# Will this change to a Trainium2 kernel pass its check?

The kernel runs 3 model parts in a row (ditl, santa, persimmon) on the 8 cores of one Trainium2 chip. It is written with Tile and Bass and kept as a source tree under src/, which a build step joins into one file. The check builds it, runs it in the instruction-level simulator with the race detector on, and compares the outputs with a reference. The source before the change passes.

## The change

~~~diff
--- a/src/ditl/ffn.py
+++ b/src/ditl/ffn.py
@@ -1,14 +1,16 @@
-from src.common import bias
+from src.common import bias, norm
 from src.common.section import section
 from src.common.types import ACT
 from src.ditl import out
 from src.santa import fold
+def hidden(m):
+    return [getattr(m, f"hid{i}") for i in range(4)]
 def up(env, m):
     nc, a = env.nc, env.arena
     with section(env, "a_up") as s:
         freed = []
         for j in range(8):
-            ps, w = a.bank(4 + j % 4), env.stream.get(f"a_up{j}")
+            ps, w, hid = a.bank(4 + j % 4), env.stream.get(f"a_up{j}"), hidden(m)[j // 2]
             if j >= 4:
                 nc.tensor.wait_ge(s.act.sem, freed[j - 4])
             for i in range(4):
@@ -18,25 +20,31 @@
             s.free(s.pe, w)
             for i in range(4):
                 n = 4 * j + i
-                s.act.up(nc.scalar.activation(m.hid[:, n, :], ps[:, i * 128 : (i + 1) * 128], ACT.Gelu_apprx_tanh, bias=m.bmod[:, 48 + n : 49 + n]))
+                s.act.up(nc.scalar.activation(hid[:, n % 8, :], ps[:, i * 128 : (i + 1) * 128], ACT.Gelu_apprx_tanh, bias=m.bmod[:, 48 + n : 49 + n]))
             freed.append(s.act.n)
-        s.free(s.pe, m.h2, *a.banks(4, 5, 6, 7))
-        s.free(s.act, m.hid, m.bmod, *a.banks(4, 5, 6, 7))
+            if j >= 4:
+                s.free(s.act, *a.banks(4 + j % 4))
+            if j % 2:
+                s.free(s.act, hid)
+        s.free(s.pe, m.h2)
+        s.free(s.act, m.bmod)
 def down(env, m):
-    nc, a, c = env.nc, env.arena, env.consts
+    nc, a, c, work = env.nc, env.arena, env.consts, env.santa.work
     fold.weights(env, env.santa)
     with section(env, "a_down", 1) as s:
-        for nb in range(2):
-            bias.start(nc, a.bank(nb), c.ones, m.brow, 1, slice(nb * 512, (nb + 1) * 512))
-        for k in range(32):
-            w = env.stream.get(f"a_down{k // 4}")
-            for nb in range(2):
-                last = nc.tensor.matmul(a.bank(nb), m.hid[:, k, :], w[:, k % 4, nb * 512 : (nb + 1) * 512], start=False, stop=k == 31)
-            if k % 4 == 3:
+        for i, cols in enumerate(out.PARTS):
+            bank = a.bank(i)[:, 0 : cols.stop - cols.start]
+            bias.start(nc, bank, c.ones, m.brow, 1, cols)
+            for k in range(32):
+                w = env.stream.get(f"a_down{k // 4}")
+                last = nc.tensor.matmul(bank, hidden(m)[k // 8][:, k % 8, :], w[:, k % 4, cols], start=False, stop=k == 31)
+                if cols is out.PARTS[-1] and k % 4 == 3:
+                    s.pe.up(last)
+                    s.free(s.pe, w)
+            if cols is not out.PARTS[-1]:
                 s.pe.up(last)
-                s.free(s.pe, w)
-        for nb in range(2):
-            out.residual(env, m, s, m.y, m.x1, nb, a.bank(nb), m.gate1)
-        s.free(s.pe, m.hid, m.brow, c.ones, *a.banks(0, 1))
-        s.free(s.dve, m.tmp, m.x1, m.gate1, m.y, *a.banks(0, 1))
+            out.residual(env, m, s, m.y, m.x1, cols, bank, m.gate1)
+            norm.stats(nc, s, m.y[:, cols], work, i)
+        s.free(s.pe, *hidden(m), m.brow, c.ones)
+        s.free(s.dve, m.tmp, m.x1, m.gate1, m.y, work, *a.banks(0, 2))
 
--- a/src/ditl/layer.py
+++ b/src/ditl/layer.py
@@ -19,6 +19,7 @@
     for name in ("b_mod", "b_up"):
         pack.load(nc.sync, name, env.ins["ditl_" + name])
     bias.load(nc.sync, m.brow, [env.ins[name][:] for name in ("ditl_b_o", "ditl_b_down")])
+    mod.load_gates(env, m)
     return pack
 def attention_half(env):
     nc, tc = env.nc, env.tc
@@ -38,16 +39,15 @@
         qkv.fold(env, m, 1)
         pack.turn(nc, env.arena.bank(7), c.ident)
         pack.out(nc, m.bmod[:], "b_mod", "b_up")
+        consts.build_sums(env)
         warm.up(env, 6, 5)
         qkv.first(env, m)
         attention.early(env, m)
-        consts.build_sums(env)
         qkv.second(env, m)
         env.stream.hold()
         weights.mod(env, 1)
         weights.out(env)
         weights.up(env, range(0, 8))
-        mod.load_gates(env, m)
         attention.run(env, m)
         exchange.gather(cc, 3, m.z1[:], m.part1[:], "R i f -> S R (i f)")
         for g, mix in enumerate((m.mix0, m.mix1)):
--- a/src/ditl/ln.py
+++ b/src/ditl/ln.py
@@ -22,7 +22,7 @@
         s.free(s.pool, m.work, c.minus_half)
 def second(env, m, s, idle):
     nc, c = env.nc, env.consts
-    ready = norm.normalise(nc, s, m.xn[:], norm.chunks(m.x1), m.work, 2, cfg.EPS, c.minus_half, idle=idle)
+    ready = norm.normalise(nc, s, m.xn[:], norm.chunks(m.x1), m.work, 3, cfg.EPS, c.minus_half, idle=idle)
     banks = norm.places(env, 2, 8)
     a, b = norm.turn(nc, s, banks, [m.xn[:, k * 128 : (k + 1) * 128] for k in range(8)], c.ident[:], ready)
     nc.vector.wait_ge(s.pe.sem, a)
--- a/src/ditl/out.py
+++ b/src/ditl/out.py
@@ -2,8 +2,9 @@
 from src.common.section import section
 from src.common.types import ADD, MUL
 from src.ditl import ln
-def residual(env, m, s, out, x, nb, bank, gate):
-    nc, cols = env.nc, slice(nb * 512, nb * 512 + 512)
+PARTS = (slice(0, 512), slice(512, 768), slice(768, 1024))
+def residual(env, m, s, out, x, cols, bank, gate):
+    nc = env.nc
     nc.vector.wait_ge(s.pe.sem, s.pe.n)
     n = s.dve.up(nc.vector.tensor_tensor(out=m.tmp[:, cols], in0=bank, in1=gate[:, cols], op=MUL))
     nc.vector.wait_ge(s.dve.sem, n)
@@ -14,18 +15,18 @@
     nc, a, c = env.nc, env.arena, env.consts
     ws = [env.stream.get(f"a_o{j}") for j in range(2)]
     with section(env, "a_out", 1) as s:
-        for nb in range(2):
-            cols = slice(nb * 512, (nb + 1) * 512)
-            bias.start(nc, a.bank(nb), c.ones, m.brow, 0, cols)
+        for i, cols in enumerate(PARTS):
+            bank = a.bank((0, 1, 6)[i])[:, 0 : cols.stop - cols.start]
+            bias.start(nc, bank, c.ones, m.brow, 0, cols)
             for r in range(8):
-                last = nc.tensor.matmul(a.bank(nb), m.mixes[:, r].rearrange("p g i -> p (g i)"), ws[r // 4][:, r % 4, cols], start=False, stop=r == 7)
+                last = nc.tensor.matmul(bank, m.mixes[:, r].rearrange("p g i -> p (g i)"), ws[r // 4][:, r % 4, cols], start=False, stop=r == 7)
             s.pe.up(last)
-            if nb == 0:
+            if i == 0:
                 env.stream.go(nc.tensor)
-            residual(env, m, s, m.x1, m.x, nb, a.bank(nb), m.gate0)
-            norm.stats(nc, s, m.x1[:, cols], m.work, nb)
-        s.free(s.pe, *ws, m.mixes, m.brow, c.ones, *a.banks(0))
-        s.free(s.dve, m.tmp, m.x, m.x1, m.gate0, m.work, *a.banks(0))
+            residual(env, m, s, m.x1, m.x, cols, bank, m.gate0)
+            norm.stats(nc, s, m.x1[:, cols], m.work, i)
+        s.free(s.pe, *ws, m.mixes, m.brow, c.ones)
+        s.free(s.dve, m.tmp, m.x, m.x1, m.gate0, m.work, *a.banks(0, 6))
 def norm_second(env, m):
     c, a = env.consts, env.arena
     with section(env, "a_ln2", 1) as s:
--- a/src/ditl/plan.py
+++ b/src/ditl/plan.py
@@ -19,7 +19,7 @@
     "pt": ([128, 2, 8, 512], BF16, A + 12 * KB),
     "xs0": ([128, 8, 8, 64], BF16, A + 12 * KB),
     "xs1": ([128, 8, 8, 64], BF16, A + 20 * KB),
-    "hid": ([128, 32, 128], BF16, A + 28 * KB),
+    **{f"hid{i}": ([128, 8, 128], BF16, A + (28 + 2 * i) * KB) for i in range(4)},
     "wf": ([128, 3, 8, 128], BF16, A + 28 * KB),
     "xt": ([128, 2, 8, 64], BF16, A + 34 * KB),
     "sh": ([128, 8], BF16, A + 36 * KB),
--- a/src/santa/attention.py
+++ b/src/santa/attention.py
@@ -1,5 +1,6 @@
 from src.common.section import section
 from src.common.types import ACT, AX, BF16, MAX
+from src.santa import qkv
 ITEMS = [(t, h) for t in (5, 4, 3, 2, 1, 0) for h in (0, 1)]
 N = len(ITEMS)
 class Attention:
@@ -7,11 +8,12 @@
         self.env, self.m, self.s, self.nc, self.c = env, m, s, env.nc, env.consts
         zero = [0] * (N + 5)
         self.maxed, self.weighed, self.turned, self.out, self.mixed, self.normed, self.back, self.last = (list(zero) for _ in range(8))
+        self.rest = qkv.Rest(env, m, s)
     def scores(self, i):
         nc, m, s, c, (t, h) = self.nc, self.m, self.s, self.c, ITEMS[i]
         pair, n = self.env.arena.bank(2 * (i % 2), 2), (t + 1) * 128
         q = m.q[:, h, t * 128 : (t + 1) * 128]
-        nc.tensor.wait_ge(s.act.sem, self.weighed[i - 2])
+        nc.tensor.wait_ge(s.act.sem, max(self.weighed[i - 2], self.rest.queries[h] if t < 3 else 0))
         for lo in range(0, n, 512):
             hi, bank = min(lo + 512, n), pair[:, lo // 512, :]
             last = nc.tensor.matmul(bank[:, : hi - lo], q, m.kt[:, lo:hi], start=True, stop=hi < n)
@@ -37,7 +39,9 @@
     def mix(self, i):
         nc, m, s, t = self.nc, self.m, self.s, ITEMS[i][0]
         bank = self.env.arena.bank(6 + i % 2)[:, 0:128]
-        nc.tensor.wait_ge(s.dve.sem, max(self.out[i], self.last[i - 2]))
+        nc.tensor.wait_ge(s.dve.sem, max(self.out[i], self.last[i - 2], self.rest.values if i == 0 else 0))
+        if i == 1:
+            nc.tensor.wait_ge(s.act.sem, self.rest.queries[0])
         for j in range(t + 1):
             last = nc.tensor.matmul(bank, m.pt[:, i % 2, j * 128 : (j + 1) * 128], m.v[:, j, :], start=j == 0, stop=j == t)
         self.mixed[i] = s.pe.up(last)
@@ -62,8 +66,11 @@
             for step, at in ((a.scores, i), (a.turn, i - 2), (a.mix, i - 3), (a.finish, i - 4)):
                 if 0 <= at < N:
                     step(at)
-        everything = env.arena.banks(*range(8))
-        s.free(s.pe, m.q, m.kt, m.v, m.p, m.pt, m.mixq, c.ident, c.causal_t, *everything)
-        s.free(s.dve, m.nm, m.sums, m.rec, m.pt, *everything)
-        s.free(s.act, m.p, m.nm, m.sums, m.rec, m.mixq, *everything)
+            a.rest.step(i)
+        banks = env.arena.banks
+        s.free(s.pe, m.q, m.kt, m.v, m.p, m.pt, m.mixq, c.ident, c.causal_t)
+        s.free(s.dve, m.v, m.sums, m.rec, m.pt, *banks(6, 7))
+        s.free(s.dve, *banks(4, 5), at=a.out[N - 1])
+        s.free(s.act, m.q, *banks(0, 2), at=a.weighed[N - 1])
+        s.free(s.act, m.p, m.nm, m.sums, m.rec, m.mixq)
 
--- a/src/santa/ffn.py
+++ b/src/santa/ffn.py
@@ -3,7 +3,7 @@
 from src.common.types import ACT, ADD
 from src.santa import config as cfg
 def up(env, m, g, part, bias, hold_pool=False):
-    nc, a, h2s, hid = env.nc, env.arena, (m.h2s0, m.h2s1)[g], (m.hid0, m.hid1)[g]
+    nc, a, h2s, hid = env.nc, env.arena, (m.h2s0, m.h2s1)[g], getattr(m, f"hid{g}{part}")
     ws = [env.stream.get(f"b_up{j}") for j in range(4)]
     with section(env, f"b_up{g}{part}", part % 2) as s:
         groups = Groups(env, s, (4, 5))
@@ -12,13 +12,12 @@
                 for k in range(cfg.KT):
                     last = nc.tensor.matmul(bank[:, 0:384], ws[k // 4][:, k % 4, n * 128 : (n + 1) * 128], h2s[:, :, k, :], start=k == 0, stop=k == cfg.KT - 1)
                 return last
-            out = hid[:, n, :].rearrange("p (t s i) -> p s t i", t=3, s=8)
+            out = hid[:, n % 2, :].rearrange("p (t s i) -> p s t i", t=3, s=8)
             gelu = lambda bank: [nc.scalar.activation(out, bank[:, 0:384].rearrange("p (s t i) -> p s t i", s=8, t=3), ACT.Gelu_apprx_tanh, bias=m.cols[:, bias + n : bias + n + 1])]
             groups.run(matmuls, (nc.scalar, s.act, gelu))
             if hold_pool and n == 0:
                 nc.gpsimd.wait_ge(s.pe.sem, s.pe.n)
                 env.stream.go(nc.tensor)
-            s.free(s.pe, a.psum[4 + n % 2])
             s.free(s.act, a.psum[4 + n % 2])
         if g == 0 and part == 3:
             nc.scalar.preload_act_table(ACT.Exp)
@@ -26,7 +25,7 @@
         s.free(s.pe, h2s, *ws)
         s.free(s.act, hid, m.cols)
 def down(env, m, g, nb):
-    nc, a, hid = env.nc, env.arena, (m.hid0, m.hid1)[g]
+    nc, a, hids = env.nc, env.arena, [getattr(m, f"hid{g}{i}") for i in range(4)]
     part = (m.part0, m.part1, m.part2, m.part0)[nb] if g else (m.part0, m.part1)[nb % 2]
     ws = [env.stream.get(f"b_down{j}") for j in range(4)]
     with section(env, f"b_down{g}{nb}", nb % 2) as s:
@@ -34,13 +33,12 @@
         for t in range(3):
             def matmuls(bank):
                 for k in range(cfg.HID):
-                    last = nc.tensor.matmul(bank, hid[:, k, t * 128 : (t + 1) * 128], ws[k // 2][:, k % 2, nb * 512 : (nb + 1) * 512], start=k == 0, stop=k == cfg.HID - 1)
+                    last = nc.tensor.matmul(bank, hids[k // 2][:, k % 2, t * 128 : (t + 1) * 128], ws[k // 2][:, k % 2, nb * 512 : (nb + 1) * 512], start=k == 0, stop=k == cfg.HID - 1)
                 return last
             groups.run(matmuls, (nc.scalar, s.act, lambda bank: [nc.scalar.copy(part[:, t, :], bank)]))
-            s.free(s.pe, a.psum[groups.banks[t % 2]])
             s.free(s.act, a.psum[groups.banks[t % 2]])
         env.stream.go(nc.tensor)
-        s.free(s.pe, hid, *ws)
+        s.free(s.pe, *hids, *ws)
         s.free(s.act, part)
     return part
 def add_up(env, m, g, nb, which, stats=None):
@@ -58,7 +56,7 @@
             nc.vector.wait_ge(s.dve.sem, n)
             s.dve.up(nc.vector.bn_stats(out=stats[rows, 6 * nb : 6 * nb + 6], in_=y[rows]))
             s.free(s.dve, stats)
-        s.free(s.pe, z, fold, *a.banks(4 + nb % 2))
+        s.free(s.pe, z, fold)
         s.free(s.dve, y, m.x1, *a.banks(4 + nb % 2))
     return y[rows]
 
--- a/src/santa/layer.py
+++ b/src/santa/layer.py
@@ -15,15 +15,13 @@
     weights.out(env, range(4))
 def attention_half(env):
     tc, m, x = env.tc, env.santa, env.ditl.y
-    with tc.collective(replica_groups=ALL, shared_outs=[m.xs0[:], m.xs1[:], m.kvs[:], m.mixes[:]], sems=4) as cc:
-        warm.up(env, 6, 7)
+    with tc.collective(replica_groups=ALL, shared_outs=[m.xs0[:], m.xs1[:], m.mixes[:]], sems=3) as cc:
+        warm.up(env, 2, 7)
         ln.first(env, m, x)
+        for slot, (g, xs) in enumerate(((1, m.xs1), (0, m.xs0))):
+            exchange.gather(cc, slot, xs[:], m.xt[:, g], "R p k i -> S p R k i")
         env.pack_b.out(env.nc, m.cols[:], "b_q", "b_m")
         fold.bias_out(env, m)
-        exchange.gather(cc, 0, m.xs1[:], m.xt[:, 1], "R p k i -> S p R k i")
-        qkv.keys_values(env, m)
-        exchange.gather(cc, 2, m.kvs[:], m.kv[:], "R p k t -> S p R k t")
-        exchange.gather(cc, 1, m.xs0[:], m.xt[:, 0], "R p k i -> S p R k i")
         env.stream.hold()
         weights.out(env, range(4, 8))
         weights.up(env, (0, 1))
@@ -32,12 +30,12 @@
         env.stream.hold()
         weights.up(env, (2, 3))
         persimmon_weights.keys(env)
-        warm.up(env, 24, 3)
-        qkv.queries(env, m)
-        qkv.order(env, m)
+        warm.up(env, 14, 3)
+        qkv.later(env, m)
+        qkv.keys(env, m)
         attention.run(env, m)
         for g, mix in ((1, m.mix1), (0, m.mix0)):
-            exchange.scatter(cc, 3, m.mixes[:, :, :, 64 * g : 64 * g + 48], mix[:], "R p h (S i) -> S p R h i", wait=g == 0, acquire=m.mixes[:])
+            exchange.scatter(cc, 2, m.mixes[:, :, :, 64 * g : 64 * g + 48], mix[:], "R p h (S i) -> S p R h i", wait=g == 0, acquire=m.mixes[:])
     warm.up(env, 16, 3)
     at = {name: env.pack_b.at[name][0] for name in env.pack_b.at}
     with tc.collective(replica_groups=ALL, shared_outs=[env.y0_all[:, :, :], m.h2s1[:]], sems=2) as cc:
--- a/src/santa/ln.py
+++ b/src/santa/ln.py
@@ -1,4 +1,4 @@
-from src.common import norm
+from src.common import norm, warm
 from src.common.section import section
 from src.common.types import ACT, ADD, BF16, MUL
 from src.santa import config as cfg
@@ -7,9 +7,7 @@
 def first(env, m, x):
     nc, c, a = env.nc, env.consts, env.arena
     with section(env, "b_ln1") as s:
-        for i in range(2):
-            norm.stats(nc, s, x[:, i * 512 : (i + 1) * 512], m.work, i)
-        ready = norm.normalise(nc, s, m.xn[:], norm.chunks(x), m.work, 2, cfg.EPS, c.minus_half)[-1]
+        ready = norm.normalise(nc, s, m.xn[:], norm.chunks(x), m.work, 3, cfg.EPS, c.minus_half, idle=warm.pace(env, 3))[-1]
         banks = norm.places(env, 0, 8)
         one, two = norm.turn(nc, s, banks, [m.xn[:, k:1024:8] for k in range(8)], c.ident[:], [ready] * 2)
         for i, (eng, up, n, lo, hi, copy) in enumerate(((nc.vector, s.dve, one, 0, 5, nc.vector.tensor_copy), (nc.scalar, s.act, two, 5, 8, nc.scalar.copy))):
@@ -19,11 +17,11 @@
         nc.scalar.preload_act_table(ACT.Exp)
         s.free(s.dve, x, m.xn, m.work, m.xt, c.minus_half, *a.banks(0))
         s.free(s.act, m.xt, *a.banks(0))
-        s.free(s.pe, c.ident, m.xn, *a.banks(0))
+        s.free(s.pe, c.ident, m.xn, c.ones, c.blocks, *a.banks(2))
         s.free(s.pool, m.work, c.minus_half)
-def second(env, m, s, cols):
+def second(env, m, s, cols, idle):
     nc, c, a = env.nc, env.consts, env.arena
-    ready = norm.normalise(nc, s, m.xn2[:], norm.chunks(m.x1), m.work, 4, cfg.EPS, c.minus_half)
+    ready = norm.normalise(nc, s, m.xn2[:], norm.chunks(m.x1), m.work, 5, cfg.EPS, c.minus_half, idle=idle)
     banks = norm.places(env, 0, 16)
     for b, n in enumerate(norm.turn(nc, s, banks, [m.xn2[:, k * 128 : (k + 1) * 128] for k in range(16)], c.ident[:], ready)):
         eng = (nc.vector, nc.scalar)[b % 2]
--- a/src/santa/out.py
+++ b/src/santa/out.py
@@ -1,4 +1,4 @@
-from src.common import bias, norm
+from src.common import bias, norm, warm
 from src.common.section import section
 from src.common.types import ADD
 from src.santa import ln
@@ -7,12 +7,15 @@
     bias.load(env.nc.sync, m.brow, halves)
 def part(nb):
     return slice(nb * 512, (nb + 1) * 512), slice(nb % 2 * 512, (nb % 2 + 1) * 512)
+PARTS = [(nb, slice(0, 512), 4 + nb) for nb in range(3)] + [(3, slice(0, 256), 7), (3, slice(256, 512), 3)]
+def within(whole, cols):
+    return slice(whole.start + cols.start, whole.start + cols.stop)
 def run(env, m, x, cols):
     nc, a, c, added = env.nc, env.arena, env.consts, []
     ws = [env.stream.get(f"b_o{j}") for j in range(8)]
     with section(env, "b_out", 1) as s:
-        for nb in range(4):
-            bank, (wide, half) = a.bank(4 + nb), part(nb)
+        for i, (nb, piece, b) in enumerate(PARTS):
+            bank, (wide, half) = a.bank(b)[:, 0 : piece.stop - piece.start], (within(whole, piece) for whole in part(nb))
             bias.start(nc, bank, c.ones, m.brow, nb // 2, half)
             for k in range(16):
                 last = nc.tensor.matmul(bank, m.mixes[:, k // 2, k % 2, :], ws[k // 2][:, k % 2, wide], start=False, stop=k == 15)
@@ -21,17 +24,17 @@
             nc.vector.wait_ge(s.pe.sem, s.pe.up(last))
             added.append(s.dve.up(nc.vector.tensor_tensor(out=m.x1[:, wide], in0=bank, in1=x[:, half], op=ADD)))
             nc.vector.wait_ge(s.dve.sem, added[-1])
-            norm.stats(nc, s, m.x1[:, wide], m.work, nb)
+            norm.stats(nc, s, m.x1[:, wide], m.work, i)
         s.free(s.pe, *ws, m.mixes)
         s.free(s.dve, x)
         for nb in range(4):
-            nc.tensor.wait_ge(s.dve.sem, added[nb])
+            nc.tensor.wait_ge(s.dve.sem, added[nb + nb // 3])
             last = bias.start(nc, a.bank(4 + nb), c.ones, m.brow, 2 + nb // 2, part(nb)[1], stop=True)
         s.pe.up(last)
-        s.free(s.pe, m.brow, c.ones, *a.banks(4, 5, 6, 7))
-        ln.second(env, m, s, cols)
-        s.free(s.pe, m.xn2, c.ident, *a.banks(0, 2))
-        s.free(s.dve, m.x1, m.xn2, m.work, m.cols, m.h2, *a.banks(0, 2, 4, 5, 6, 7))
+        s.free(s.pe, m.brow, *a.banks(4, 5, 6, 7))
+        ln.second(env, m, s, cols, warm.pace(env, 3))
+        s.free(s.pe, m.xn2, c.ident, c.ones, c.blocks, *a.banks(2))
+        s.free(s.dve, m.x1, m.xn2, m.work, m.cols, m.h2, *a.banks(0, 2))
         s.free(s.act, m.h2, m.cols, *a.banks(0, 2))
         s.free(s.pool, m.work, c.minus_half)
 def add_bias(env, m):
--- a/src/santa/plan.py
+++ b/src/santa/plan.py
@@ -15,15 +15,13 @@
     "xt": ([128, 2, 8, 48], BF16, A + 40 * KB),
     "xs0": ([128, 8, 8, 48], BF16, A + 12 * KB),
     "xs1": ([128, 8, 8, 48], BF16, A + 18 * KB),
-    "kv": ([128, 2, 96], BF16, A + 42 * KB),
-    "kvs": ([128, 8, 2, 96], BF16, A + 24 * KB),
     "q": ([128, 2, 768], BF16, A + 28 * KB),
     "kt": ([128, 768], BF16, A + 31 * KB),
     "vt": ([128, 768], BF16, A + 32 * KB + 512),
     "v": ([128, 6, 128], BF16, A + 34 * KB),
     "mixes": ([128, 8, 2, 128], BF16, A + 36 * KB),
-    "p": ([128, 3, 768], BF16, A + 44 * KB),
-    "pt": ([128, 2, 768], BF16, A + 49 * KB),
+    "p": ([128, 3, 768], BF16, A + 18 * KB),
+    "pt": ([128, 2, 768], BF16, A + 24 * KB),
     "mixq": ([128, 2, 128], BF16, A + 52 * KB),
     "nm": ([128, 12], F32, A + 52 * KB + 512),
     "sums": ([128, 12], F32, A + 52 * KB + 576),
@@ -35,8 +33,7 @@
     "h2": ([128, 2, 16, 48], BF16, A + 24 * KB),
     "h2s1": ([128, 8, 16, 48], BF16, A + 40 * KB),
     "h2s0": ([128, 8, 16, 48], BF16, A + 52 * KB),
-    "hid0": ([128, 8, 384], BF16, A + 28 * KB),
-    "hid1": ([128, 8, 384], BF16, A + 34 * KB),
+    **{f"hid{g}{i}": ([128, 2, 384], BF16, A + (28 + 6 * g) * KB + 1536 * i) for g in range(2) for i in range(4)},
     "part0": ([128, 3, 512], BF16, A + 20 * KB),
     "part1": ([128, 3, 512], BF16, A + 23 * KB),
     "part2": ([128, 3, 512], BF16, A),
--- a/src/santa/qkv.py
+++ b/src/santa/qkv.py
@@ -1,55 +1,56 @@
-from src.common.groups import Groups
 from src.common.section import section
-from src.common.types import ACT, BF16
+from src.common.types import ACT, ADD, BF16, MUL
 from src.santa import config as cfg
-def keys_values(env, m):
+Q0, Q1, K, V = range(4)
+def project(env, m, s, g, i, b, eng, go=False):
+    nc, xs, bank, cols = env.nc, (m.xs0, m.xs1)[g], env.arena.bank(b)[:, 0:384], slice(384 * g, 384 * g + 384)
+    for k in range(8):
+        last = nc.tensor.matmul(bank, m.wf[:, k, 128 * i : 128 * i + 128], xs[:, :, k, :], start=k == 0, stop=k == 7)
+        if go and k == 0:
+            env.stream.go(nc.tensor)
+    out, scale, bias = (m.q[:, 0, cols], m.q[:, 1, cols], m.kt[:, cols], m.vt[:, cols])[i], cfg.SCALE if i < K else 1.0, m.bias[:, i : i + 1]
+    eng.wait_ge(s.pe.sem, s.pe.up(last))
+    if eng is nc.vector:
+        return s.dve.up(nc.vector.tensor_scalar(out=out, in0=bank, scalar1=scale, scalar2=bias, op0=MUL, op1=ADD))
+    return s.act.up(nc.scalar.activation(out, bank, ACT.Identity, bias=bias, scale=scale))
+def turn_values(env, m, s, g, count, n, bank):
+    nc = env.nc
+    nc.tensor.wait_ge(count.sem, n)
+    for t in range(3):
+        last = nc.tensor.transpose(bank[:, 128 * t : 128 * t + 128], m.vt[:, 384 * g + 128 * t : 384 * g + 128 * t + 128], env.consts.ident[:])
+    nc.vector.wait_ge(s.pe.sem, s.pe.up(last))
+    return s.dve.up(nc.vector.tensor_copy(m.v[:, 3 * g : 3 * g + 3, :], bank.rearrange("p (t f) -> p t f", t=3)))
+def later(env, m):
+    nc, a, c = env.nc, env.arena, env.consts
+    with section(env, "b_qkv1") as s:
+        project(env, m, s, 1, K, 4, nc.scalar)
+        s.free(s.act, *a.banks(4))
+        n = project(env, m, s, 1, V, 5, nc.vector)
+        s.free(s.dve, *a.banks(5))
+        project(env, m, s, 1, Q0, 6, nc.scalar)
+        turn_values(env, m, s, 1, s.dve, n, a.bank(0).bitcast(BF16)[:, 0:384])
+        project(env, m, s, 1, Q1, 7, nc.vector)
+        s.free(s.pe, m.xs1, m.wf, m.vt, c.ident)
+        s.free(s.act, m.kt, m.q, m.bias, *a.banks(6))
+        s.free(s.dve, m.vt, m.v, m.q, m.bias, *a.banks(0, 7))
+def keys(env, m):
     nc, a = env.nc, env.arena
-    with section(env, "b_kv", 1) as s:
-        for i in range(2):
-            ps = a.bank(4 + i)[:, 0:96]
-            for k in range(8):
-                last = nc.tensor.matmul(ps, m.wf[:, k, 256 + 128 * i : 384 + 128 * i], m.xt[:, :, k, :], start=k == 0, stop=k == 7)
-            n, bias = s.pe.up(last), m.bias[:, 2 + i : 3 + i]
-            (nc.vector, nc.scalar)[i].wait_ge(s.pe.sem, n)
-            if i == 0:
-                s.dve.up(nc.vector.tensor_scalar_add(m.kv[:, i, :], ps, bias))
-            else:
-                s.act.up(nc.scalar.activation(m.kv[:, i, :], ps, ACT.Identity, bias=bias))
-        s.free(s.pe, m.wf, m.xt, *a.banks(4, 5))
-        s.free(s.dve, m.kv, m.bias, *a.banks(4))
-        s.free(s.act, m.kv, m.bias, *a.banks(5))
-def queries(env, m):
-    nc, a = env.nc, env.arena
-    with section(env, "b_q") as s:
-        groups = Groups(env, s, (4, 5, 6, 7))
-        for g, xs in ((1, m.xs1), (0, m.xs0)):
-            for h in range(2):
-                def matmuls(bank):
-                    for k in range(8):
-                        last = nc.tensor.matmul(bank[:, 0:384], m.wf[:, k, h * 128 : (h + 1) * 128], xs[:, :, k, :], start=k == 0, stop=k == 7)
-                        if g + h + k == 0:
-                            env.stream.go(nc.tensor)
-                    return last
-                out, bias = m.q[:, h, g * 384 : (g + 1) * 384], m.bias[:, h : h + 1]
-                groups.run(matmuls, (nc.scalar, s.act, lambda bank: [nc.scalar.activation(out, bank[:, 0:384], ACT.Identity, bias=bias, scale=cfg.SCALE)]))
-            s.free(s.pe, xs)
-        s.free(s.pe, m.wf, *a.banks(4, 5, 6, 7))
-        s.free(s.act, m.q, m.bias, *a.banks(4, 5, 6, 7))
-def order(env, m):
-    nc, a, c = env.nc, env.arena, env.consts
-    ps = a.bank(0).bitcast(BF16)
-    with section(env, "b_order", 1) as s:
-        for g in range(2):
-            for i, (dst, copy, up) in enumerate(((m.kt, nc.scalar.copy, s.act), (m.vt, nc.vector.tensor_copy, s.dve))):
-                src = m.kvs[:, :, i, g * 48 : (g + 1) * 48]
-                up.up(copy(dst[:, g * 384 : (g + 1) * 384].rearrange("p (r i) -> p r i", r=8), src))
-        s.free(s.act, m.kt, m.kvs)
-        s.free(s.dve, m.kvs)
-        nc.tensor.wait_ge(s.dve.sem, s.dve.n)
-        for t in range(6):
-            last = nc.tensor.transpose(ps[:, t * 128 : (t + 1) * 128], m.vt[:, t * 128 : (t + 1) * 128], c.ident[:])
-        nc.vector.wait_ge(s.pe.sem, s.pe.up(last))
-        s.dve.up(nc.vector.tensor_copy(m.v[:], ps[:, 0:768].rearrange("p (t f) -> p t f", t=6)))
-        s.free(s.pe, m.vt, c.ident, *a.banks(0))
-        s.free(s.dve, m.vt, m.v, *a.banks(0))
+    with section(env, "b_k0", 1) as s:
+        project(env, m, s, 0, K, 5, nc.scalar, go=True)
+        s.free(s.pe, m.xs0, m.wf)
+        s.free(s.act, m.kt, m.bias, *a.banks(5))
+class Rest:
+    def __init__(self, env, m, s):
+        self.env, self.m, self.s, self.bank, self.queries = env, m, s, env.arena.bank, [0, 0]
+    def step(self, i):
+        env, m, s, act = self.env, self.m, self.s, self.env.nc.scalar
+        if i == 1:
+            self.vt = project(env, m, s, 0, V, 6, act)
+        if i == 2:
+            self.values = turn_values(env, m, s, 0, s.act, self.vt, self.bank(6).bitcast(BF16)[:, 640:1024])
+            self.queries[0] = project(env, m, s, 0, Q0, 7, act)
+        if i == 4:
+            self.queries[1] = project(env, m, s, 0, Q1, 1, act)
+            s.free(s.pe, m.xs0, m.wf, m.vt)
+            s.free(s.act, m.vt, m.bias)
 
~~~

## Review

The diff moves the V, Q0 and Q1 projections of group 0 into the loop of src/santa/attention.py through qkv.Rest (K of group 0 goes to qkv.keys), and changes the waits of scores and mix and the frees at the end of run. This look is to show the whole of the old attention loop: which engine writes each bank at each item, which waits guard banks 0 to 7, and where m.v, m.q and m.kt are read.

~~~text
$ cat -n src/santa/attention.py | sed -n '1,72p'
1	from src.common.section import section
2	from src.common.types import ACT, AX, BF16, MAX
3	ITEMS = [(t, h) for t in (5, 4, 3, 2, 1, 0) for h in (0, 1)]
4	N = len(ITEMS)
5	class Attention:
6	    def __init__(self, env, m, s):
7	        self.env, self.m, self.s, self.nc, self.c = env, m, s, env.nc, env.consts
8	        zero = [0] * (N + 5)
9	        self.maxed, self.weighed, self.turned, self.out, self.mixed, self.normed, self.back, self.last = (list(zero) for _ in range(8))
10	    def scores(self, i):
11	        nc, m, s, c, (t, h) = self.nc, self.m, self.s, self.c, ITEMS[i]
12	        pair, n = self.env.arena.bank(2 * (i % 2), 2), (t + 1) * 128
13	        q = m.q[:, h, t * 128 : (t + 1) * 128]
14	        nc.tensor.wait_ge(s.act.sem, self.weighed[i - 2])
15	        for lo in range(0, n, 512):
16	            hi, bank = min(lo + 512, n), pair[:, lo // 512, :]
17	            last = nc.tensor.matmul(bank[:, : hi - lo], q, m.kt[:, lo:hi], start=True, stop=hi < n)
18	        last = nc.tensor.matmul(bank[:, n - 128 - lo : n - lo], c.ident[:], c.causal_t[:], start=False, stop=True)
19	        nc.vector.wait_ge(s.pe.sem, s.pe.up(last))
20	        flat = pair.rearrange("p b f -> p (b f)")[:, :n]
21	        self.maxed[i] = s.dve.up(nc.vector.tensor_reduce(out=m.nm[:, i : i + 1], in_=flat, axis=AX, op=MAX, negate=True))
22	        nc.scalar.wait_ge(s.dve.sem, self.maxed[i])
23	        nc.scalar.wait_ge(s.pe.sem, self.turned[i - 3])
24	        self.weighed[i] = s.act.up(nc.scalar.activation(m.p[:, i % 3, :n], flat, ACT.Exp, bias=m.nm[:, i : i + 1], accum_out=m.sums[:, i : i + 1]))
25	    def turn(self, i):
26	        nc, m, s, c, n = self.nc, self.m, self.s, self.c, (ITEMS[i][0] + 1) * 128
27	        bank = self.env.arena.bank(4 + i % 2).bitcast(BF16)
28	        nc.tensor.wait_ge(s.act.sem, self.weighed[i])
29	        nc.tensor.wait_ge(s.dve.sem, self.out[i - 2])
30	        for j in range(0, n, 128):
31	            last = nc.tensor.transpose(bank[:, j : j + 128], m.p[:, i % 3, j : j + 128], c.ident[:])
32	        self.turned[i] = s.pe.up(last)
33	        nc.vector.wait_ge(s.act.sem, self.weighed[i])
34	        s.dve.up(nc.vector.reciprocal(m.rec[:, i : i + 1], m.sums[:, i : i + 1]))
35	        nc.vector.wait_ge(s.pe.sem, self.turned[i])
36	        self.out[i] = s.dve.up(nc.vector.tensor_copy(m.pt[:, i % 2, :n], bank[:, :n]))
37	    def mix(self, i):
38	        nc, m, s, t = self.nc, self.m, self.s, ITEMS[i][0]
39	        bank = self.env.arena.bank(6 + i % 2)[:, 0:128]
40	        nc.tensor.wait_ge(s.dve.sem, max(self.out[i], self.last[i - 2]))
41	        for j in range(t + 1):
42	            last = nc.tensor.matmul(bank, m.pt[:, i % 2, j * 128 : (j + 1) * 128], m.v[:, j, :], start=j == 0, stop=j == t)
43	        self.mixed[i] = s.pe.up(last)
44	        nc.scalar.wait_ge(s.pe.sem, self.mixed[i])
45	        nc.scalar.wait_ge(s.dve.sem, self.out[i])
46	        self.normed[i] = s.act.up(nc.scalar.activation(m.mixq[:, i % 2, :], bank, ACT.Copy, scale=m.rec[:, i : i + 1]))
47	    def finish(self, i):
48	        nc, m, s, c, (t, h) = self.nc, self.m, self.s, self.c, ITEMS[i]
49	        bank = self.env.arena.bank(6 + i % 2).bitcast(BF16)[:, 512:640]
50	        nc.tensor.wait_ge(s.act.sem, self.normed[i])
51	        self.back[i] = s.pe.up(nc.tensor.transpose(bank, m.mixq[:, i % 2, :], c.ident[:]))
52	        nc.vector.wait_ge(s.pe.sem, self.back[i])
53	        mix = (m.mix0, m.mix1)[t // 3]
54	        self.last[i] = s.dve.up(nc.vector.tensor_copy(mix[:, h, (t % 3) * 128 : (t % 3 + 1) * 128], bank))
55	        if i in (5, 11):
56	            s.free(s.dve, mix)
57	def run(env, m):
58	    c = env.consts
59	    with section(env, "b_attention") as s:
60	        a = Attention(env, m, s)
61	        for i in range(N + 4):
62	            for step, at in ((a.scores, i), (a.turn, i - 2), (a.mix, i - 3), (a.finish, i - 4)):
63	                if 0 <= at < N:
64	                    step(at)
65	        everything = env.arena.banks(*range(8))
66	        s.free(s.pe, m.q, m.kt, m.v, m.p, m.pt, m.mixq, c.ident, c.causal_t, *everything)
67	        s.free(s.dve, m.nm, m.sums, m.rec, m.pt, *everything)
68	        s.free(s.act, m.p, m.nm, m.sums, m.rec, m.mixq, *everything)
~~~

Those lines show scores on tensor and banks 0 to 3, turn on 4 and 5, mix and finish on 6 and 7, with waits on s.act and s.dve. From the new free with at= and the split releases: where is section with its free defined, and where are arena.bank, banks and psum defined?

~~~text
$ grep -rnE '^def |^class |    def |psum|tile_release|release|acquire' src/common
src/common/tokens.py:3:def own_rows(x, pid):
src/common/tokens.py:5:def all_rows(out):
src/common/norm.py:2:def stats(nc, s, x, work, i):
src/common/norm.py:4:def normalise(nc, s, out, x, work, groups, eps, minus_half, rows=slice(0, 128), idle=lambda count, n: None):
src/common/norm.py:19:def chunks(x):
src/common/norm.py:21:def places(env, first, n):
src/common/norm.py:23:def turn(nc, s, banks, cols, ident, ready):
src/common/warm.py:2:def one(env, bank):
src/common/warm.py:5:def pace(env, bank):
src/common/warm.py:6:    def f(count, n):
src/common/warm.py:11:def up(env, n, bank, which=0):
src/common/bias.py:1:def load(eng, rows, vectors):
src/common/bias.py:4:def start(nc, bank, ones, rows, i, cols, stop=False):
src/common/section.py:3:class Count:
src/common/section.py:4:    def __init__(self, sem):
src/common/section.py:6:    def up(self, inst, by=1):
src/common/section.py:10:class Section:
src/common/section.py:11:    def __init__(self, sems, done):
src/common/section.py:15:    def free(self, count, *tensors, at=None):
src/common/section.py:18:def section(env, name, which=0):
src/common/arena.py:4:class Arena:
src/common/arena.py:5:    def __init__(self, nc, stack):
src/common/arena.py:10:        pairs = [nc.alloc_psum_tensor(f"pair{i}", [P, 2, BANK], F32) for i in range(2)]
src/common/arena.py:11:        self.psum = [pairs[0], pairs[0], pairs[1], pairs[1], *(nc.alloc_psum_tensor(f"bank{i}", [P, 1, BANK], F32) for i in range(4, 8))]
src/common/arena.py:12:    def place(self, name, shape, dtype, at):
src/common/arena.py:18:    def table(self, layer, rows):
src/common/arena.py:23:    def bank(self, i, n=1):
src/common/arena.py:24:        return self.psum[i][:, :, :] if n == 2 else self.psum[i][:, i % 2 if i < 4 else 0, :]
src/common/arena.py:25:    def banks(self, *which):
src/common/arena.py:26:        return list({id(self.psum[i]): self.psum[i] for i in which}.values())
src/common/arena.py:27:class Table:
src/common/groups.py:1:class Groups:
src/common/groups.py:2:    def __init__(self, env, s, banks):
src/common/groups.py:5:    def run(self, matmuls, *outs):
src/common/stream.py:6:class Stream:
src/common/stream.py:7:    def __init__(self, env):
src/common/stream.py:12:    def hold(self):
src/common/stream.py:14:    def pause(self):
src/common/stream.py:20:    def go(self, engine):
src/common/stream.py:23:    def load(self, name, shape, srcs, slot):
(66 lines in all)
~~~

The lines show pairs of banks 0 to 3 as shared PSUM tensors (src/common/arena.py:10-11), so banks(0) also gives up bank 1, and free with at is at src/common/section.py:15. From the diff hunk of src/santa/layer.py: what is loaded, turned and folded ahead of ln.first, which banks does it hold, and does anything still live lie in a bank that the new warm.pace(env, 3) writes?

~~~text
$ cat -n src/santa/layer.py | sed -n '1,80p'
1	from src.common import exchange, warm
2	from src.common.types import ALL
3	from src.ditl import layer as ditl
4	from src.persimmon import layer as persimmon
5	from src.persimmon import weights as persimmon_weights
6	from src.santa import attention, ffn, fold, ln, out, plan, qkv, weights
7	def load(env):
8	    env.santa = env.arena.table("b", plan.TABLE)
9	    env.pack_b = fold.load(env, env.santa)
10	    env.nc.vector.memset(env.santa.mixes[:], 0.0)
11	def early(env):
12	    nc, m = env.nc, env.santa
13	    env.pack_b.turn(nc, env.arena.bank(3), env.consts.ident)
14	    fold.bias(env, m)
15	    weights.out(env, range(4))
16	def attention_half(env):
17	    tc, m, x = env.tc, env.santa, env.ditl.y
18	    with tc.collective(replica_groups=ALL, shared_outs=[m.xs0[:], m.xs1[:], m.kvs[:], m.mixes[:]], sems=4) as cc:
19	        warm.up(env, 6, 7)
20	        ln.first(env, m, x)
21	        env.pack_b.out(env.nc, m.cols[:], "b_q", "b_m")
22	        fold.bias_out(env, m)
23	        exchange.gather(cc, 0, m.xs1[:], m.xt[:, 1], "R p k i -> S p R k i")
24	        qkv.keys_values(env, m)
25	        exchange.gather(cc, 2, m.kvs[:], m.kv[:], "R p k t -> S p R k t")
26	        exchange.gather(cc, 1, m.xs0[:], m.xt[:, 0], "R p k i -> S p R k i")
27	        env.stream.hold()
28	        weights.out(env, range(4, 8))
29	        weights.up(env, (0, 1))
30	        out.load(env, m)
31	        persimmon.load(env)
32	        env.stream.hold()
33	        weights.up(env, (2, 3))
34	        persimmon_weights.keys(env)
35	        warm.up(env, 24, 3)
36	        qkv.queries(env, m)
37	        qkv.order(env, m)
38	        attention.run(env, m)
39	        for g, mix in ((1, m.mix1), (0, m.mix0)):
40	            exchange.scatter(cc, 3, m.mixes[:, :, :, 64 * g : 64 * g + 48], mix[:], "R p h (S i) -> S p R h i", wait=g == 0, acquire=m.mixes[:])
41	    warm.up(env, 16, 3)
42	    at = {name: env.pack_b.at[name][0] for name in env.pack_b.at}
43	    with tc.collective(replica_groups=ALL, shared_outs=[env.y0_all[:, :, :], m.h2s1[:]], sems=2) as cc:
44	        ditl.finish(env, cc, 1)
45	        out.run(env, m, x, (at["g_m"], at["b_m"]))
46	        exchange.gather(cc, 0, m.h2s1[:], m.h2[:, 1], "R p k i -> S p R k i")
47	    env.b_up = at["b_up"]
48	    persimmon.coefficients(env)
49	    persimmon.turn_keys(env)
50	    out.add_bias(env, m)
51	    warm.up(env, 4, 3)
52	def down(env, cc, slot, g, nb):
53	    m = env.santa
54	    part = ffn.down(env, m, g, nb)
55	    exchange.scatter(cc, slot, getattr(m, f"z{nb}")[:], part[:], "R (S i) t f -> S (R i) t f", i=16)
56	def add_up(env, cc, slot, g, nb, which):
57	    m, dst = env.santa, env.y1[g][nb]
58	    y = ffn.add_up(env, m, g, nb, which, env.persimmon.work if g else None)
59	    exchange.to_core_0(env, cc, slot, [dst[r] for r in range(8)], y, dst)
60	def store(env, g, nb):
61	    cols = slice(nb * 512, (nb + 1) * 512)
62	    with exchange.on_core_0(env):
63	        env.nc.sync.dma_start(out=env.outs[1][384 * g : 384 * g + 384, cols].rearrange("(r i) f -> r i f", i=48), in_=env.y1[g][nb])
64	def block_1(env):
65	    tc, m, stream = env.tc, env.santa, env.stream
66	    stream.hold()
67	    weights.down(env)
68	    landing = [m.h2s0[:], m.z0[:], m.z1[:], m.z2[:], m.z3[:], env.y1[1][0:2]]
69	    with tc.collective(replica_groups=ALL, shared_outs=landing, sems=7) as cc:
70	        for part in range(4):
71	            ffn.up(env, m, 1, part, env.b_up, hold_pool=part == 0)
72	            stream.pause()
73	            if part == 0:
74	                exchange.gather(cc, 6, m.h2s0[:], m.h2[:, 0], "R p k i -> S p R k i")
75	        ditl.store(env, (0,))
76	        for nb in range(4):
77	            down(env, cc, nb, 1, nb)
78	            stream.pause()
79	            if nb == 0:
80	                ditl.store(env, (2,))
~~~

The grep on src/common did not print the bodies of free, section and the warm functions. From warm.pace and pack_b in the diff: where does each warm, pace, turn and pack call stand over src, what bank argument does it pass, and what does the body of free and of section do?

~~~text
$ grep -rnE 'warm\.|pace\(|pack_b|pack\.|fold\.(weights|bias_out|run|load)|idle|class Count|self\.n |\.free = |at is None|def free|def section|yield' src
src/ditl/layer.py:20:        pack.load(nc.sync, name, env.ins["ditl_" + name])
src/ditl/layer.py:39:        pack.turn(nc, env.arena.bank(7), c.ident)
src/ditl/layer.py:40:        pack.out(nc, m.bmod[:], "b_mod", "b_up")
src/ditl/layer.py:41:        warm.up(env, 6, 5)
src/ditl/layer.py:57:        warm.up(env, 4, 7)
src/ditl/layer.py:62:    warm.up(env, 3, 7)
src/ditl/layer.py:64:    warm.up(env, 4, 7)
src/ditl/mod.py:28:    yield
src/ditl/ln.py:23:def second(env, m, s, idle):
src/ditl/ln.py:25:    ready = norm.normalise(nc, s, m.xn[:], norm.chunks(m.x1), m.work, 2, cfg.EPS, c.minus_half, idle=idle)
src/ditl/attention.py:80:        p.run([unit(env, m, g, h) for g in range(2) for h in range(2)], first, early, lambda: [warm.one(env, 0) for _ in range(3)])
src/ditl/ffn.py:27:    fold.weights(env, env.santa)
src/ditl/qkv.py:73:def free(env, m, s, xs, banks):
src/ditl/out.py:32:        ln.second(env, m, s, warm.pace(env, 7))
src/ditl/pipeline.py:41:    def run(self, units, first, steps, idle):
src/ditl/pipeline.py:70:        idle()
src/common/norm.py:4:def normalise(nc, s, out, x, work, groups, eps, minus_half, rows=slice(0, 128), idle=lambda count, n: None):
src/common/norm.py:7:    idle(s.dve, 2)
src/common/norm.py:11:    idle(s.dve, 4)
src/common/norm.py:15:    idle(s.pool, 2)
src/common/norm.py:29:            yield s.pe.up(last)
src/common/warm.py:5:def pace(env, bank):
src/common/section.py:3:class Count:
src/common/section.py:5:        self.sem, self.n = sem, 0
src/common/section.py:8:        self.n += by
src/common/section.py:15:    def free(self, count, *tensors, at=None):
src/common/section.py:16:        self.done.setdefault((count.sem, count.n if at is None else at), []).extend(t[:] for t in tensors)
src/common/section.py:18:def section(env, name, which=0):
src/common/section.py:22:        yield s
src/common/exchange.py:36:        yield
src/santa/layer.py:9:    env.pack_b = fold.load(env, env.santa)
src/santa/layer.py:13:    env.pack_b.turn(nc, env.arena.bank(3), env.consts.ident)
src/santa/layer.py:19:        warm.up(env, 6, 7)
src/santa/layer.py:21:        env.pack_b.out(env.nc, m.cols[:], "b_q", "b_m")
src/santa/layer.py:22:        fold.bias_out(env, m)
src/santa/layer.py:35:        warm.up(env, 24, 3)
src/santa/layer.py:41:    warm.up(env, 16, 3)
src/santa/layer.py:42:    at = {name: env.pack_b.at[name][0] for name in env.pack_b.at}
src/santa/layer.py:51:    warm.up(env, 4, 3)
src/santa/fold.py:11:        pack.load(nc.sync, name, env.ins["santa_" + name])
(42 lines in all)
~~~

src/santa/layer.py:13 turns pack_b into bank 3 and line 21 runs pack_b.out only after ln.first, and the change puts warm.pace(env, 3) inside ln.first. Hazard A: the pacing matmuls overwrite the turned columns in bank 3. From pack_b.turn and pack_b.out: does out still read PSUM, which part of the bank, under which wait, and who frees the bank?

~~~text
$ cat -n src/common/columns.py | sed -n '1,50p'
1	from src.common.types import BF16, P
2	class Pack:
3	    def __init__(self, rows):
4	        self.rows, self.at, self.used, self.bank = rows, {}, 0, None
5	    def load(self, eng, name, vector):
6	        n = vector.shape[0] // P
7	        self.at[name] = (self.used, n)
8	        eng.dma_start(out=self.rows[self.used : self.used + n, :], in_=vector[:].rearrange("(n p) -> n p", p=P))
9	        self.used += n
10	    def turn(self, nc, bank, ident):
11	        self.bank = bank.bitcast(BF16)[:, : self.used]
12	        nc.tensor.transpose(self.bank, self.rows[: self.used, :], ident[: self.used, : self.used])
13	    def out(self, nc, dst, first, last):
14	        lo, hi = self.at[first][0], sum(self.at[last])
15	        nc.vector.tensor_copy(dst, self.bank[:, lo:hi])
~~~

pack_b.turn leaves bfloat16 columns from the start of bank 3 (src/common/columns.py:11-12) and out copies them on vector straight from that PSUM (line 15), with no tile or section of its own. From warm.pace in the diff: which part of the bank does one pacing matmul write, with start or without, what does pace wait for, and does anything give the bank up?

~~~text
$ cat -n src/common/warm.py | sed -n '1,30p'
1	from src.common.section import section
2	def one(env, bank):
3	    c = env.consts
4	    return env.nc.tensor.matmul(env.arena.bank(bank), c.ones[:], c.blocks[:].rearrange("p b f -> p (b f)"), start=True, stop=True)
5	def pace(env, bank):
6	    def f(count, n):
7	        env.nc.tensor.wait_ge(count.sem, count.n)
8	        for _ in range(n):
9	            one(env, bank)
10	    return f
11	def up(env, n, bank, which=0):
12	    c = env.consts
13	    with section(env, "warm", which) as s:
14	        for _ in range(n):
15	            last = one(env, bank)
16	        s.pe.up(last)
17	        s.free(s.pe, c.ones, c.blocks, *env.arena.banks(bank))
~~~

One pacing matmul writes the bank from column 0 with start=True (src/common/warm.py:4), and pace makes tensor wait for the count handed to it (line 7) and frees nothing. Hazard A stands while bank 3 is turned before ln.first and its columns are taken after it. From fold.bias and fold.bias_out in src/santa/layer.py:14 and 22: what reads the turned bank or m.cols, and which banks do fold.bias, bias_out and fold.weights use?

~~~text
$ cat -n src/santa/fold.py | sed -n '1,70p'
1	from src.common import columns
2	from src.common.section import section
3	from src.common.types import ADD, MUL
4	from src.santa import config as cfg
5	def load(env, m):
6	    nc = env.nc
7	    for i, name in enumerate(("santa_g_a", "santa_b_a")):
8	        nc.sync.dma_start(out=m.ga[:, i], in_=env.ins[name][:].rearrange("(h p k) -> p h k", p=128, k=8))
9	    pack = columns.Pack(m.rows)
10	    for name in ("b_q", "b_k", "b_v", "b_up", "g_m", "b_m"):
11	        pack.load(nc.sync, name, env.ins["santa_" + name])
12	    return pack
13	def weights(env, m):
14	    nc, wkv, wq = env.nc, env.stream.get("b_kv"), env.stream.get("b_q")
15	    with section(env, "b_fold", 1) as s:
16	        s.dve.up(nc.vector.tensor_copy(m.ga32[:], m.ga[:]))
17	        nc.vector.wait_ge(s.dve.sem, s.dve.n)
18	        for k in range(8):
19	            for i, (w1, w2, view) in enumerate((
20	                (wq[:, 0, k, :], wq[:, 1, k, :], lambda t: t),
21	                (wkv[:, :, 0, k, :], wkv[:, :, 1, k, :], lambda t: t.rearrange("p (i c) -> p i c", i=2)),
22	            )):
23	                n = s.dve.up(nc.vector.tensor_scalar_mul(view(m.fold[:, i, :]), w2, m.ga32[:, 0, 1, k : k + 1]))
24	                nc.vector.wait_ge(s.dve.sem, n)
25	                s.dve.up(nc.vector.scalar_tensor_tensor(out=view(m.wf[:, k, 256 * i : 256 * i + 256]), in0=w1, scalar=m.ga32[:, 0, 0, k : k + 1], in1=view(m.fold[:, i, :]), op0=MUL, op1=ADD))
26	        s.free(s.dve, m.ga, m.ga32, m.fold, m.wf, wkv, wq)
27	def bias(env, m):
28	    nc, wkv, wq, ps = env.nc, env.stream.get("b_kv"), env.stream.get("b_q"), env.arena.bank(6)
29	    with section(env, "b_bias", 0) as s:
30	        for i in range(4):
31	            for h in range(2):
32	                for k in range(8):
33	                    w = wq[:, h, k, 128 * i : 128 * i + 128] if i < 2 else wkv[:, i - 2, h, k, :]
34	                    last = nc.tensor.matmul(ps[:, i : i + 1], w, m.ga[:, 1, h, k : k + 1], start=h + k == 0, stop=h * k == 7)
35	        s.pe.up(last)
36	        s.free(s.pe, wkv, wq, m.ga, *env.arena.banks(6))
37	def bias_out(env, m):
38	    env.nc.vector.tensor_tensor(out=m.bias[:], in0=env.arena.bank(6)[:, 0:4], in1=m.cols[:, 0:4], op=ADD)
39	    env.nc.vector.tensor_scalar_mul(m.bias[:, 0:2], m.bias[:, 0:2], cfg.SCALE)
~~~

The warm lines left open when the turn stands against ln.first. From santa.early and the ditl hunks of the diff: does src/ditl/layer.py call santa.early, and where does it call ffn.up, ffn.down and norm_second?

~~~text
$ cat -n src/ditl/layer.py | sed -n '8,86p'
8	    runs = tokens.own_rows(env.ins["ditl_x"], env.pid)
9	    for i, eng in ((2, nc.scalar), (0, nc.sync), (1, nc.scalar), (3, nc.sync)):
10	        p, n, rows = runs[i]
11	        eng.dma_start(out=m.x[p : p + n, :], in_=rows)
12	        if i == 2:
13	            mod.load(env, m)
14	    weights.mod(env, 0)
15	    weights.qkv(env)
16	    mod.load_first(env, m)
17	    qkv.load(env, m)
18	    pack = columns.Pack(m.rows)
19	    for name in ("b_mod", "b_up"):
20	        pack.load(nc.sync, name, env.ins["ditl_" + name])
21	    bias.load(nc.sync, m.brow, [env.ins[name][:] for name in ("ditl_b_o", "ditl_b_down")])
22	    return pack
23	def attention_half(env):
24	    nc, tc = env.nc, env.tc
25	    m = env.ditl = env.arena.table("a", plan.TABLE)
26	    nc.vector.memset(m.v[:], 1.0)
27	    landing = [m.z0[:], m.z1[:], m.xs0[:], m.xs1[:], m.mixes[:]]
28	    with tc.collective(replica_groups=ALL, shared_outs=landing, sems=5) as cc:
29	        pack = start(env)
30	        c = consts.build(env)
31	        mod.silu(env, m)
32	        ln.first(env, m)
33	        exchange.gather(cc, 0, m.z0[:], m.part0[:], "R i f -> S R (i f)")
34	        for g, xs in enumerate((m.xs0, m.xs1)):
35	            exchange.gather(cc, 1 + g, xs[:], m.xt[:, g], "R p k i -> S p R k i")
36	        consts.build_rest(env)
37	        qkv.prepare(env, m)
38	        qkv.fold(env, m, 1)
39	        pack.turn(nc, env.arena.bank(7), c.ident)
40	        pack.out(nc, m.bmod[:], "b_mod", "b_up")
41	        warm.up(env, 6, 5)
42	        qkv.first(env, m)
43	        attention.early(env, m)
44	        consts.build_sums(env)
45	        qkv.second(env, m)
46	        env.stream.hold()
47	        weights.mod(env, 1)
48	        weights.out(env)
49	        weights.up(env, range(0, 8))
50	        mod.load_gates(env, m)
51	        attention.run(env, m)
52	        exchange.gather(cc, 3, m.z1[:], m.part1[:], "R i f -> S R (i f)")
53	        for g, mix in enumerate((m.mix0, m.mix1)):
54	            exchange.scatter(cc, 4, m.mixes[:, :, g, :], mix[:], "R p (S i) -> S p R i", wait=g == 1, acquire=m.mixes[:])
55	        mod.gate(env, m, 0, 0)
56	        mod.columns(env, m, 0)
57	        warm.up(env, 4, 7)
58	def feed_forward_half(env, load_next):
59	    m = env.ditl
60	    out.run(env, m)
61	    mod.gate(env, m, 1, 0)
62	    warm.up(env, 3, 7)
63	    out.norm_second(env, m)
64	    warm.up(env, 4, 7)
65	    env.stream.hold()
66	    santa_weights.projections(env)
67	    weights.down(env, range(0, 2))
68	    load_next(env)
69	    ffn.up(env, m)
70	    weights.down(env, range(2, 8))
71	    ffn.down(env, m)
72	def finish(env, cc, slot):
73	    m = env.ditl
74	    exchange.to_core_0(env, cc, slot, [env.y0_all[r] for r in range(8)], m.y[:], env.y0_all[:, :, :])
75	def store(env, parts):
76	    if not parts:
77	        return
78	    with exchange.on_core_0(env):
79	        for p, n, rows in (tokens.all_rows(env.outs[0])[i] for i in parts):
80	            env.nc.sync.dma_start(out=rows.rearrange("i r f -> r i f"), in_=env.y0_all[:, p : p + n, :])
~~~

Those lines show ffn.up and ffn.down called in feed_forward_half (src/ditl/layer.py:69 and 71); the listing before them shows fold.bias and bias_out on bank 6, and m.cols[:, 0:4] feeding m.bias (src/santa/fold.py:38). Neither shows who calls santa.early. From early and c.blocks: where is early called against attention_half, and what shape does blocks have?

~~~text
$ grep -rnE 'early\(|santa\.|load_next|blocks|c\.ones|ones\b.*=|"(rows|cols|bias|wf|work|xn|x1)":' src
src/ditl/layer.py:43:        attention.early(env, m)
src/ditl/layer.py:58:def feed_forward_half(env, load_next):
src/ditl/layer.py:68:    load_next(env)
src/ditl/plan.py:5:    "x1": ([128, 1024], F32, A + 2 * KB),
src/ditl/plan.py:6:    "xn": ([128, 1024], BF16, A + 6 * KB),
src/ditl/plan.py:7:    "work": ([128, 64], F32, A + 8 * KB),
src/ditl/plan.py:13:    "cols": ([128, 48], F32, A + 8 * KB + 480),
src/ditl/plan.py:15:    "rows": ([80, 128], BF16, A + 9 * KB + 32),
src/ditl/plan.py:23:    "wf": ([128, 3, 8, 128], BF16, A + 28 * KB),
src/ditl/mod.py:17:    nc.tensor.matmul(ps, m.srow[:], c.ones[0:1, 0:1], start=True, stop=True)
src/ditl/mod.py:36:            last = nc.tensor.matmul(ps[:, 8 * h + k : 8 * h + k + 1], m.z0[:, 1024 * h + k : 1024 * h + 1024 : 8], c.ones[0:8, 0:1], start=True, stop=True)
src/ditl/mod.py:45:            last = nc.tensor.matmul(ps[:, i : i + 1], z[:, i * 128 : (i + 1) * 128], c.ones[0:8, 0:1], start=True, stop=True)
src/ditl/mod.py:51:        s.free(s.pe, z, c.ones, *env.arena.banks(0))
src/ditl/mod.py:59:            nc.tensor.matmul(bank, c.ones[0:8, :], m.z1[:, cols], start=True, stop=False)
src/ditl/mod.py:60:            n = s.pe.up(nc.tensor.matmul(bank, c.ones[0:1, :], m.bgate[:, g, half * 512 : (half + 1) * 512], start=False, stop=True))
src/ditl/mod.py:63:        s.free(s.pe, m.z1, m.bgate, c.ones, *a.banks(4, 5))
src/ditl/attention.py:29:        return nc.vector.tensor_tensor(out=out, in0=src, in1=c.blocks[free : free + 64], op=MUL)
src/ditl/attention.py:61:def early(env, m):
src/ditl/attention.py:81:        s.free(s.pe, m.q, m.k, m.v, m.pt, m.mw, m.mixq, c.ident, c.ones, c.blocks, *env.arena.banks(*range(8)))
src/ditl/attention.py:82:        s.free(s.dve, m.q, m.mw, m.mx, m.rec, m.mixq, c.blocks, *env.arena.banks(6, 7))
src/ditl/ffn.py:30:            bias.start(nc, a.bank(nb), c.ones, m.brow, 1, slice(nb * 512, (nb + 1) * 512))
src/ditl/ffn.py:40:        s.free(s.pe, m.hid, m.brow, c.ones, *a.banks(0, 1))
src/ditl/qkv.py:33:            nc.tensor.matmul(col, m.b3[0:1, i, :], c.ones[0:1, 0:1], start=False, stop=True)
src/ditl/qkv.py:37:        nc.vector.wait_ge(s.pe.sem, s.pe.up(nc.tensor.matmul(row, c.ones[0:1, 0:1], m.b3[0:1, V, :], start=False, stop=True)))
src/ditl/qkv.py:40:        s.free(s.pe, w, m.z0, m.sh, m.b3, c.ones, *a.banks(6))
src/ditl/qkv.py:65:        nc.tensor.matmul(ps.rearrange("p (j f) -> p j f", j=4), c.ones[0:1, :], m.vrow[:].unsqueeze(1).broadcast_to([1, 4, 128]), start=True, stop=False, skip_group_check=True)
src/ditl/out.py:19:            bias.start(nc, a.bank(nb), c.ones, m.brow, 0, cols)
src/ditl/out.py:27:        s.free(s.pe, *ws, m.mixes, m.brow, c.ones, *a.banks(0))
src/ditl/out.py:33:        s.free(s.pe, m.xn, c.ident, c.ones, c.blocks, *a.banks(2, 7))
src/schedule.py:6:    ditl.feed_forward_half(env, santa.load)
src/schedule.py:7:    santa.early(env)
src/schedule.py:8:    santa.attention_half(env)
src/schedule.py:9:    santa.block_1(env)
src/schedule.py:10:    santa.block_0(env)
src/common/warm.py:4:    return env.nc.tensor.matmul(env.arena.bank(bank), c.ones[:], c.blocks[:].rearrange("p b f -> p (b f)"), start=True, stop=True)
src/common/warm.py:17:        s.free(s.pe, c.ones, c.blocks, *env.arena.banks(bank))
src/common/bias.py:4:def start(nc, bank, ones, rows, i, cols, stop=False):
src/common/bias.py:6:    return nc.tensor.matmul(bank, ones[p, 0 : bank.shape[0]], rows[p, cols], start=True, stop=stop)
src/common/consts.py:6:    "blocks": ([P, 4, P], BF16, 512),
src/common/consts.py:26:    nc.gpsimd.memset(c.ones32[:], 1.0)
(66 lines in all)
~~~

From the section and free seen in src/common/section.py:15-22: which accesses does a section declare to Tile, and does it order the vector copy of pack_b.out behind the pacing matmuls of ln.first?

~~~text
$ cat -n src/common/section.py | sed -n '1,40p'
1	from contextlib import contextmanager
2	ENGINES = ("pe", "act", "dve", "pool", "sp")
3	class Count:
4	    def __init__(self, sem):
5	        self.sem, self.n = sem, 0
6	    def up(self, inst, by=1):
7	        inst.then_inc(self.sem, by)
8	        self.n += by
9	        return self.n
10	class Section:
11	    def __init__(self, sems, done):
12	        self.done = done
13	        for name, sem in zip(ENGINES, sems):
14	            setattr(self, name, Count(sem))
15	    def free(self, count, *tensors, at=None):
16	        self.done.setdefault((count.sem, count.n if at is None else at), []).extend(t[:] for t in tensors)
17	@contextmanager
18	def section(env, name, which=0):
19	    done = {}
20	    s = Section(env.sems[which], done)
21	    with env.tc.tile_critical(name=name, done=done):
22	        yield s
23	        for e in ENGINES:
24	            c = getattr(s, e)
25	            if c.n:
26	                done.setdefault((c.sem, c.n), [])
~~~

src/schedule.py:6-8 runs early just before santa.attention_half, blocks is 4 by 128 columns (src/common/consts.py:6), and a section hands tile_critical the dict done, in which free lists tensors under a semaphore and a count (section.py:16-21). From norm.normalise in the diff: does idle always run, where do the statistics of 3 or 5 groups lie in work beside the other values, and does each read there wait?

~~~text
$ cat -n src/common/norm.py | sed -n '1,40p'
1	from src.common.types import ADD, BF16, MUL, POW, SUB
2	def stats(nc, s, x, work, i):
3	    return s.dve.up(nc.vector.bn_stats(out=work[:, 6 * i : 6 * i + 6], in_=x))
4	def normalise(nc, s, out, x, work, groups, eps, minus_half, rows=slice(0, 128), idle=lambda count, n: None):
5	    w, at = work[rows], 6 * groups
6	    nc.vector.wait_ge(s.dve.sem, s.dve.n)
7	    idle(s.dve, 2)
8	    n = s.dve.up(nc.vector.bn_aggr(out=w[:, at : at + 2], in_=w[:, :at]))
9	    nc.vector.wait_ge(s.dve.sem, n)
10	    n = s.dve.up(nc.vector.tensor_scalar(out=w[:, at + 2 : at + 3], in0=w[:, at + 1 : at + 2], scalar1=eps, scalar2=None, op0=ADD))
11	    idle(s.dve, 4)
12	    nc.gpsimd.wait_ge(s.dve.sem, n)
13	    r = w[:, at + 3 : at + 4]
14	    n = s.pool.up(nc.gpsimd.tensor_tensor(out=r, in0=w[:, at + 2 : at + 3], in1=minus_half[rows], op=POW))
15	    idle(s.pool, 2)
16	    nc.vector.wait_ge(s.pool.sem, n)
17	    return [s.dve.up(nc.vector.tensor_scalar(out=out[:, i * 512 : (i + 1) * 512], in0=part, scalar1=w[:, at : at + 1], scalar2=r, op0=SUB, op1=MUL))
18	            for i, part in enumerate(x)]
19	def chunks(x):
20	    return [x[:, i : i + 512] for i in range(0, x.shape[1], 512)]
21	def places(env, first, n):
22	    return [(env.arena.bank(first + 2 * (k // 8) + (k % 8 > 4)).bitcast(BF16)[:, at * 128 : (at + 1) * 128]) for k in range(n) for at in ((k % 8) % 5,)]
23	def turn(nc, s, banks, cols, ident, ready):
24	    for k, (dst, src) in enumerate(zip(banks, cols)):
25	        if k % 4 == 0:
26	            nc.tensor.wait_ge(s.dve.sem, ready[k // 4])
27	        last = nc.tensor.transpose(dst, src, ident)
28	        if k % 8 in (4, 7):
29	            yield s.pe.up(last)
~~~

From the plan hunk of the diff, hazard B: p now lies at 18 KB and pt at 24 KB. Which other tiles of the santa table share bytes with p, pt, xs1, wf, work and the split hid tiles, and are any of those live during attention?

~~~text
$ cat -n src/santa/plan.py | sed -n '1,55p'
1	from src.common.types import BF16, F32, KB
2	A = 4 * KB
3	T = A + 196 * KB
4	TABLE = {
5	    "wf": ([128, 8, 512], BF16, A + 44 * KB),
6	    "ga": ([128, 2, 2, 8], BF16, A + 58 * KB + 512),
7	    "ga32": ([128, 2, 2, 8], F32, A + 58 * KB + 576),
8	    "fold": ([128, 2, 256], F32, A + 59 * KB),
9	    "rows": ([44, 128], BF16, A + 96 * KB),
10	    "cols": ([128, 44], F32, T + 6688),
11	    "bias": ([128, 4], F32, T + 6880),
12	    "work": ([128, 64], F32, A + 8 * KB),
13	    "brow": ([128, 1024], BF16, A),
14	    "xn": ([128, 1024], BF16, A + 6 * KB),
15	    "xt": ([128, 2, 8, 48], BF16, A + 40 * KB),
16	    "xs0": ([128, 8, 8, 48], BF16, A + 12 * KB),
17	    "xs1": ([128, 8, 8, 48], BF16, A + 18 * KB),
18	    "kv": ([128, 2, 96], BF16, A + 42 * KB),
19	    "kvs": ([128, 8, 2, 96], BF16, A + 24 * KB),
20	    "q": ([128, 2, 768], BF16, A + 28 * KB),
21	    "kt": ([128, 768], BF16, A + 31 * KB),
22	    "vt": ([128, 768], BF16, A + 32 * KB + 512),
23	    "v": ([128, 6, 128], BF16, A + 34 * KB),
24	    "mixes": ([128, 8, 2, 128], BF16, A + 36 * KB),
25	    "p": ([128, 3, 768], BF16, A + 44 * KB),
26	    "pt": ([128, 2, 768], BF16, A + 49 * KB),
27	    "mixq": ([128, 2, 128], BF16, A + 52 * KB),
28	    "nm": ([128, 12], F32, A + 52 * KB + 512),
29	    "sums": ([128, 12], F32, A + 52 * KB + 576),
30	    "rec": ([128, 12], F32, A + 52 * KB + 640),
31	    "mix0": ([128, 2, 384], BF16, A + 64 * KB),
32	    "mix1": ([128, 2, 384], BF16, A + 65 * KB + 512),
33	    "x1": ([128, 2048], F32, A + 12 * KB),
34	    "xn2": ([128, 2048], BF16, A + 20 * KB),
35	    "h2": ([128, 2, 16, 48], BF16, A + 24 * KB),
36	    "h2s1": ([128, 8, 16, 48], BF16, A + 40 * KB),
37	    "h2s0": ([128, 8, 16, 48], BF16, A + 52 * KB),
38	    "hid0": ([128, 8, 384], BF16, A + 28 * KB),
39	    "hid1": ([128, 8, 384], BF16, A + 34 * KB),
40	    "part0": ([128, 3, 512], BF16, A + 20 * KB),
41	    "part1": ([128, 3, 512], BF16, A + 23 * KB),
42	    "part2": ([128, 3, 512], BF16, A),
43	    **{f"z{i}": ([128, 3, 512], BF16, A + (64 + 3 * i) * KB) for i in range(4)},
44	    **{f"y{i}": ([128, 512], BF16, A + (4 + i) * KB) for i in range(4)},
45	}
~~~

Hazard A fires: norm.places(env, 0, 8) uses banks 0 and 1, while idle at src/common/norm.py:7, 11 and 15 runs 2, 4 and 2 matmuls into bank 3. Hazard B closes for p (18 to 22.5 KB, over xs1) and pt (24 to 27 KB): wf is at 44 KB, xs0 ends at 18 KB. Does the changed kernel compute wrong values from the lost columns?

## Verdict

1. The change passes warm.pace(env, 3) to the normalise of santa ln.first, and pack_b.out still follows it.
2. Before: src/schedule.py:7 runs early, src/santa/layer.py:13 transposes the columns into bank 3, and line 21 copies them after ln.first. Its transposes go to banks 0 and 1 (src/common/norm.py:22), and warm.up at line 19 uses bank 7.
3. Now: norm.py:7, 11 and 15 run 8 matmuls with start=True (src/common/warm.py:4), each over 4 x 128 columns from column 0 of bank 3. The 44 columns read at src/common/columns.py:15 start there too. Tensor runs the turn first, then the pacing. The section declares banks(2), the pair holding bank 3, so the copy is likely ordered after it: no race, a written bank, finite but wrong numbers for b_q to b_m.
4. Bytes: p lies in 18 to 22.5 KB, over xs1, which b_qkv1 frees; pt in 24 to 27 KB; wf starts at 44 KB. No clash among these.
5. Banks: the V and Q0 projections use 6 and 7 ahead of mix, which waits on values and queries[0]. Q1 uses bank 1 after scores(4) waits for weighed[2]; scores from item 4 on use at most 512 columns.
6. Statistics: 3 or 5 groups move the later values along (norm.py:5).
7. Open: Tile's handling of at= and the weighting of unequal groups in bn_aggr were not read. Step 3 weighs most: wrong values.

Forecast: wrong values.

## The check

~~~text
tile_stack_ditl_santa_persimmon.py: 50 modules, 1850 lines
Relative error of output 0 in the simulator: 2.409e-03
Relative error of output 1 in the simulator: 3.122e+00
Relative error of output 2 in the simulator: 3.098e+00
E   AssertionError: relative error 3.121625e+00 > 2e-2 in output 1
E   assert 3.1216253476224853 < 0.02
1 failed
~~~

## Finding the cause

The check ran to the end and failed on values: output 0 is at 2.409e-03, output 1 at 3.122e+00 and output 2 at 3.098e+00 against a limit of 2e-2, with no race or uninitialized message in that output. From hazard A: what are the exact lines of the changed ln.first that pace into bank 3 and free the pair holding it?

~~~text
$ cat -n src/santa/ln.py | sed -n '1,32p'
1	from src.common import norm, warm
2	from src.common.section import section
3	from src.common.types import ACT, ADD, BF16, MUL
4	from src.santa import config as cfg
5	def halves(ap):
6	    return ap.rearrange("p k (g i) -> p g k i", g=2)[:, :, :, 0:48]
7	def first(env, m, x):
8	    nc, c, a = env.nc, env.consts, env.arena
9	    with section(env, "b_ln1") as s:
10	        ready = norm.normalise(nc, s, m.xn[:], norm.chunks(x), m.work, 3, cfg.EPS, c.minus_half, idle=warm.pace(env, 3))[-1]
11	        banks = norm.places(env, 0, 8)
12	        one, two = norm.turn(nc, s, banks, [m.xn[:, k:1024:8] for k in range(8)], c.ident[:], [ready] * 2)
13	        for i, (eng, up, n, lo, hi, copy) in enumerate(((nc.vector, s.dve, one, 0, 5, nc.vector.tensor_copy), (nc.scalar, s.act, two, 5, 8, nc.scalar.copy))):
14	            eng.wait_ge(s.pe.sem, n)
15	            src = halves(a.bank(i).bitcast(BF16)[:, 0 : (hi - lo) * 128].rearrange("p (k t) -> p k t", k=hi - lo))
16	            up.up(copy(m.xt[:, :, lo:hi, :], src))
17	        nc.scalar.preload_act_table(ACT.Exp)
18	        s.free(s.dve, x, m.xn, m.work, m.xt, c.minus_half, *a.banks(0))
19	        s.free(s.act, m.xt, *a.banks(0))
20	        s.free(s.pe, c.ident, m.xn, c.ones, c.blocks, *a.banks(2))
21	        s.free(s.pool, m.work, c.minus_half)
22	def second(env, m, s, cols, idle):
23	    nc, c, a = env.nc, env.consts, env.arena
24	    ready = norm.normalise(nc, s, m.xn2[:], norm.chunks(m.x1), m.work, 5, cfg.EPS, c.minus_half, idle=idle)
25	    banks = norm.places(env, 0, 16)
26	    for b, n in enumerate(norm.turn(nc, s, banks, [m.xn2[:, k * 128 : (k + 1) * 128] for k in range(16)], c.ident[:], ready)):
27	        eng = (nc.vector, nc.scalar)[b % 2]
28	        eng.wait_ge(s.pe.sem, n)
29	        for k in range(8 * (b // 2) + 5 * (b % 2), 8 * (b // 2) + (5, 8)[b % 2]):
30	            gain, bias = (m.cols[:, i + k : i + k + 1] for i in cols)
31	            out, src = m.h2[:, :, k, :], banks[k].rearrange("p (g i) -> p g i", g=2)[:, :, 0:48]
32	            if b % 2 == 0:
~~~

Bank 7 is a candidate for the pacing, since warm.up already passes 7 there. From bank and banks in the diff: which lines over src/santa of the changed kernel use bank 7, and does any of them hold a live value in it between santa.early and the copy of pack_b.out?

~~~text
$ grep -rnE 'bank\(|banks\(|warm\.(up|pace|one)\(|Groups\(' src/santa
src/santa/layer.py:13:    env.pack_b.turn(nc, env.arena.bank(3), env.consts.ident)
src/santa/layer.py:19:        warm.up(env, 2, 7)
src/santa/layer.py:33:        warm.up(env, 14, 3)
src/santa/layer.py:39:    warm.up(env, 16, 3)
src/santa/layer.py:49:    warm.up(env, 4, 3)
src/santa/fold.py:28:    nc, wkv, wq, ps = env.nc, env.stream.get("b_kv"), env.stream.get("b_q"), env.arena.bank(6)
src/santa/fold.py:36:        s.free(s.pe, wkv, wq, m.ga, *env.arena.banks(6))
src/santa/fold.py:38:    env.nc.vector.tensor_tensor(out=m.bias[:], in0=env.arena.bank(6)[:, 0:4], in1=m.cols[:, 0:4], op=ADD)
src/santa/ln.py:10:        ready = norm.normalise(nc, s, m.xn[:], norm.chunks(x), m.work, 3, cfg.EPS, c.minus_half, idle=warm.pace(env, 3))[-1]
src/santa/ln.py:15:            src = halves(a.bank(i).bitcast(BF16)[:, 0 : (hi - lo) * 128].rearrange("p (k t) -> p k t", k=hi - lo))
src/santa/ln.py:18:        s.free(s.dve, x, m.xn, m.work, m.xt, c.minus_half, *a.banks(0))
src/santa/ln.py:19:        s.free(s.act, m.xt, *a.banks(0))
src/santa/ln.py:20:        s.free(s.pe, c.ident, m.xn, c.ones, c.blocks, *a.banks(2))
src/santa/attention.py:14:        pair, n = self.env.arena.bank(2 * (i % 2), 2), (t + 1) * 128
src/santa/attention.py:29:        bank = self.env.arena.bank(4 + i % 2).bitcast(BF16)
src/santa/attention.py:41:        bank = self.env.arena.bank(6 + i % 2)[:, 0:128]
src/santa/attention.py:53:        bank = self.env.arena.bank(6 + i % 2).bitcast(BF16)[:, 512:640]
src/santa/attention.py:72:        s.free(s.dve, m.v, m.sums, m.rec, m.pt, *banks(6, 7))
src/santa/attention.py:73:        s.free(s.dve, *banks(4, 5), at=a.out[N - 1])
src/santa/attention.py:74:        s.free(s.act, m.q, *banks(0, 2), at=a.weighed[N - 1])
src/santa/ffn.py:9:        groups = Groups(env, s, (4, 5))
src/santa/ffn.py:32:        groups = Groups(env, s, (6, 7) if nb % 2 == 0 else (7, 6))
src/santa/ffn.py:46:    z, ps, cols = getattr(m, f"z{nb}"), env.arena.bank(4 + nb % 2), slice(nb * 512, (nb + 1) * 512)
src/santa/ffn.py:60:        s.free(s.dve, y, m.x1, *a.banks(4 + nb % 2))
src/santa/qkv.py:6:    nc, xs, bank, cols = env.nc, (m.xs0, m.xs1)[g], env.arena.bank(b)[:, 0:384], slice(384 * g, 384 * g + 384)
src/santa/qkv.py:27:        s.free(s.act, *a.banks(4))
src/santa/qkv.py:29:        s.free(s.dve, *a.banks(5))
src/santa/qkv.py:31:        turn_values(env, m, s, 1, s.dve, n, a.bank(0).bitcast(BF16)[:, 0:384])
src/santa/qkv.py:34:        s.free(s.act, m.kt, m.q, m.bias, *a.banks(6))
src/santa/qkv.py:35:        s.free(s.dve, m.vt, m.v, m.q, m.bias, *a.banks(0, 7))
src/santa/qkv.py:41:        s.free(s.act, m.kt, m.bias, *a.banks(5))
src/santa/qkv.py:50:            self.values = turn_values(env, m, s, 0, s.act, self.vt, self.bank(6).bitcast(BF16)[:, 640:1024])
src/santa/out.py:18:            bank, (wide, half) = a.bank(b)[:, 0 : piece.stop - piece.start], (within(whole, piece) for whole in part(nb))
src/santa/out.py:32:            last = bias.start(nc, a.bank(4 + nb), c.ones, m.brow, 2 + nb // 2, part(nb)[1], stop=True)
src/santa/out.py:34:        s.free(s.pe, m.brow, *a.banks(4, 5, 6, 7))
src/santa/out.py:35:        ln.second(env, m, s, cols, warm.pace(env, 3))
src/santa/out.py:36:        s.free(s.pe, m.xn2, c.ident, c.ones, c.blocks, *a.banks(2))
src/santa/out.py:37:        s.free(s.dve, m.x1, m.xn2, m.work, m.cols, m.h2, *a.banks(0, 2))
src/santa/out.py:38:        s.free(s.act, m.h2, m.cols, *a.banks(0, 2))
src/santa/out.py:45:            s.dve.up(nc.vector.tensor_tensor(out=m.x1[:, wide], in0=a.bank(4 + nb), in1=m.x1[:, wide], op=ADD))
(41 lines in all)
~~~

src/santa/ln.py:10 and 20 hold the pacing into bank 3 and the free of its pair; of the printed src/santa lines that name a bank between the turn and pack_b.out, only warm.up at src/santa/layer.py:19 passes 7, and its output is unused. Does pacing in bank 7 bring outputs 1 and 2 below the limit of 2e-2?

The message gives relative error 3.121625e+00 in output 1; output 2 is wrong too, while output 0 is right. santa.early transposes the packed columns into bank 3 (src/santa/layer.py:13, src/common/columns.py:11-12). ln.first follows, and only then pack_b.out copies the columns from that PSUM (columns.py:15). The change gave ln.first idle=warm.pace(env, 3) (src/santa/ln.py:10), so the idle calls at src/common/norm.py:7, 11 and 15 run 2, 4 and 2 matmuls with start=True over the 512 columns of bank 3 (src/common/warm.py:4). The copy then takes what the pacing left there in place of b_q to b_m, which feed m.bias (src/santa/fold.py:38) and the later uses of m.cols. Bank 7 holds nothing live there.

~~~diff
--- a/src/santa/ln.py
+++ b/src/santa/ln.py
@@ -7,7 +7,7 @@
 def first(env, m, x):
     nc, c, a = env.nc, env.consts, env.arena
     with section(env, "b_ln1") as s:
-        ready = norm.normalise(nc, s, m.xn[:], norm.chunks(x), m.work, 3, cfg.EPS, c.minus_half, idle=warm.pace(env, 3))[-1]
+        ready = norm.normalise(nc, s, m.xn[:], norm.chunks(x), m.work, 3, cfg.EPS, c.minus_half, idle=warm.pace(env, 7))[-1]
         banks = norm.places(env, 0, 8)
         one, two = norm.turn(nc, s, banks, [m.xn[:, k:1024:8] for k in range(8)], c.ident[:], [ready] * 2)
         for i, (eng, up, n, lo, hi, copy) in enumerate(((nc.vector, s.dve, one, 0, 5, nc.vector.tensor_copy), (nc.scalar, s.act, two, 5, 8, nc.scalar.copy))):
@@ -17,7 +17,7 @@
         nc.scalar.preload_act_table(ACT.Exp)
         s.free(s.dve, x, m.xn, m.work, m.xt, c.minus_half, *a.banks(0))
         s.free(s.act, m.xt, *a.banks(0))
-        s.free(s.pe, c.ident, m.xn, c.ones, c.blocks, *a.banks(2))
+        s.free(s.pe, c.ident, m.xn, c.ones, c.blocks, *a.banks(0, 7))
         s.free(s.pool, m.work, c.minus_half)
 def second(env, m, s, cols, idle):
     nc, c, a = env.nc, env.consts, env.arena
~~~

The check likely passes: bank 3 keeps the turned columns until pack_b.out copies them, so outputs 1 and 2 likely fall to the size of the error of output 0, about 2e-3. Banks 0 and 7 in the free of tensor likely order later users of both banks.

~~~text
tile_stack_ditl_santa_persimmon.py: 50 modules, 1850 lines
Relative error of output 0 in the simulator: 2.409e-03
Relative error of output 1 in the simulator: 4.773e-03
Relative error of output 2 in the simulator: 5.057e-03
1 passed
~~~

The fix was run again with one part left out at a time (lines of the changed kernel):
- src/santa/ln.py:10: needed; without it: E   concourse._compat.FailWithoutRetryException: tile_critical(done=...) section critical_1997_b_ln1 (traced at src/common/section.py:21): no instruction of the body reads or writes bank7: name an acc
- src/santa/ln.py:20: needed; without it: E   concourse._compat.FailWithoutRetryException: tile_critical(done=...) section critical_1997_b_ln1 (traced at src/common/section.py:21): no instruction of the body reads or writes pair1: name an acc

## Why

santa.early transposes the packed columns into bank 3 (src/santa/layer.py:13), and pack_b.out copies them from that PSUM on vector after ln.first (src/common/columns.py:15). The change gave ln.first warm.pace(env, 3), whose matmuls, with start=True, cover all 512 columns of bank 3 (src/common/warm.py:4) before the copy. Outputs 1 and 2 then had errors of 3.122 and 3.098. Pacing in bank 7, with the tensor engine's free naming banks 0 and 7, brought 4.773e-03 and 5.057e-03. The runs do not isolate the bank from the free: with either edit left out, the build refused the kernel.

In this kernel the check failed when ln.first paced in bank 3 between pack_b.turn and pack_b.out, and passed without that pacing in the source before the change and with it in bank 7.

Read before the verdict: src/santa/attention.py:1-72, src/santa/layer.py:1-80, src/common/columns.py:1-50, src/common/warm.py:1-30, src/santa/fold.py:1-70, src/ditl/layer.py:8-86, src/common/section.py:1-40, src/common/norm.py:1-40, src/santa/plan.py:1-55.
